# Will this change to a Trainium2 kernel pass its check?

The kernel runs 3 model parts in a row (gemma1b, dsv2, olmo1) on the 8 cores of one Trainium2 chip. It is written with Tile and Bass and kept as a source tree under src/, which a build step joins into one file. The check builds it, runs it in the instruction-level simulator with the race detector on, and compares the outputs with a reference. The source before the change passes.

## The change

~~~diff
--- a/src/schedule.py
+++ b/src/schedule.py
@@ -105,14 +105,15 @@
             fold.fold_tile(k, "wkv", i)
     for j in range(7):
         up(1, j)
+        if j > 3:
+            fold.fold_tile(k, "wq", j - 4)
     act_tables.use(k, "exp")
     for n, bank in enumerate((4, 5, 6, 7, 4, 5)):
         mlp.down_part(k, n // 3, n % 3, bank, n % 3 == 1)
-        for i in {0: (0, 1), 1: (2, 3), 3: (4, 5), 4: (6, 7)}.get(n, ()):
-            fold.fold_tile(k, "wq", i)
-    fold.fold_tile(k, "wq", 8)
+        fold.fold_tile(k, "wq", n + 3)
+    late(0), late(1)
     fold.fold_lift(k)
-    late(0), late(1), late(2)
+    late(2)
     finish.start(k, 0, 7)
     late(3)
     finish.end(k, 0, 4)
@@ -142,10 +143,13 @@
 def turn_keys(k, banks, *halves):
     for n in halves:
         o_keys.turn_half(k, n // 2, n % 2, banks[n % 2], n % 2 == 1)
-def stream_for_mlp(k):
-    for name, first in (("gate", 4), ("up", 0)):
-        for k0 in range(first, 16, 4):
-            d_inputs.load_up(k, name, k0, k0 + 4, k.m["yr", 0])
+def stream_for_mlp(k, part):
+    if part == 0:
+        for k0 in (4, 8, 12):
+            d_inputs.load_up(k, "gate", k0, k0 + 4, k.m["yr", 0])
+        return
+    for k0 in (0, 4, 8, 12):
+        d_inputs.load_up(k, "up", k0, k0 + 4, k.m["kvT", 1])
     d_inputs.load_down(k, k.m["folded"])
     k.m["kT free"] = k.m["up done", 2]
 def dsv2_attention(k):
@@ -157,40 +161,41 @@
     project.latents(k, 1, 4)
     project.rotate_keys(k, 1, 3)
     queries(k, 1, (5, 6, 7))
+    stream_for_mlp(k, 1)
     lift_half(k, 0, (4, 5, 2, 3))
     d_attend.scores(k, 0, 0, 6)
     d_attend.scores(k, 0, 1, 7)
     d_attend.softmax(k, 0, (6, 7))
-    lift_half(k, 1, (4, 5, 0, 1))
-    for chunk, free in ((0, k.m["query", 1, 1]), (1, k.m["query", 1, 1]), (2, [k.m["kn", 1, 1], k.m["d_v", 1]])):
-        o_inputs.load_keys(k, chunk, free)
+    warm(k, 6, 0)
     d_attend.turn_probs(k, 0, 0, 2)
     d_attend.turn_probs(k, 0, 1, 3)
     d_attend.mix(k, 0, 0, 6)
     d_attend.mix(k, 0, 1, 7)
+    lift_half(k, 1, (4, 5, 0, 1))
+    for chunk, free in ((0, k.m["query", 1, 1]), (1, k.m["query", 1, 1]), (2, [k.m["kn", 1, 1], k.m["d_v", 1]])):
+        o_inputs.load_keys(k, chunk, free)
     d_attend.scores(k, 1, 0, 4)
     d_attend.scores(k, 1, 1, 5)
     d_attend.softmax(k, 1, (4, 5))
-    turn_keys(k, (0, 1), 0)
     finish.start(k, 2, 0)
     finish.end(k, 2, 1)
     d_attend.turn_probs(k, 1, 0, 2)
     d_attend.turn_probs(k, 1, 1, 3)
     d_attend.mix(k, 1, 0, 6)
     d_attend.mix(k, 1, 1, 7)
-    turn_keys(k, (2, 3), 1, 2, 3)
     d_out.w_o(k, 0, 4)
     d_out.residual(k, 0, 4)
-    turn_keys(k, (6, 7), 4)
-    d_out.send(k, 0, 0)
+    turn_keys(k, (0, 1), 0)
+    d_out.send(k, 0, 2)
+    turn_keys(k, (0, 1), 1, 2, 3)
     d_out.w_o(k, 1, 5)
     for chunk in (3, 4, 5):
         o_inputs.load_keys(k, chunk, k.m["d_out", 1] if chunk == 3 else k.m["keys read", chunk - 4])
     d_out.residual(k, 1, 5)
+    turn_keys(k, (6, 7), 4)
+    d_out.send(k, 1, 2)
     turn_keys(k, (6, 7), 5)
-    d_out.send(k, 1, 1)
     finish.rows(k, 1, (2, 3))
-    warm(k, 6, 2)
     o_project.prepare(k)
     d_mlp.zero_rows(k)
 def stream_for_olmo1(k):
@@ -266,7 +271,7 @@
     gemma1b_out(k)
     stream_for_dsv2(k)
     gemma1b_mlp(k)
-    stream_for_mlp(k)
+    stream_for_mlp(k, 0)
     dsv2_attention(k)
     stream_for_olmo1(k)
     dsv2_mlp_and_olmo1(k)
~~~

## Review

This call reads src/schedule.py, as it stood before the change, from line 140: what is the full order of dsv2_attention and what follows it?

~~~text
$ cat -n src/schedule.py | sed -n '140,219p'
140	    lift.scale_keys(k, g, 0, a)
141	    lift.scale_keys(k, g, 1, b)
142	def turn_keys(k, banks, *halves):
143	    for n in halves:
144	        o_keys.turn_half(k, n // 2, n % 2, banks[n % 2], n % 2 == 1)
145	def stream_for_mlp(k):
146	    for name, first in (("gate", 4), ("up", 0)):
147	        for k0 in range(first, 16, 4):
148	            d_inputs.load_up(k, name, k0, k0 + 4, k.m["yr", 0])
149	    d_inputs.load_down(k, k.m["folded"])
150	    k.m["kT free"] = k.m["up done", 2]
151	def dsv2_attention(k):
152	    project.latents(k, 0, 4)
153	    project.rotate_keys(k, 0, 3)
154	    queries(k, 0, (5, 6, 7))
155	    gemma1b_down(k, 2)
156	    finish.rows(k, 0, (3, 4))
157	    project.latents(k, 1, 4)
158	    project.rotate_keys(k, 1, 3)
159	    queries(k, 1, (5, 6, 7))
160	    lift_half(k, 0, (4, 5, 2, 3))
161	    d_attend.scores(k, 0, 0, 6)
162	    d_attend.scores(k, 0, 1, 7)
163	    d_attend.softmax(k, 0, (6, 7))
164	    lift_half(k, 1, (4, 5, 0, 1))
165	    for chunk, free in ((0, k.m["query", 1, 1]), (1, k.m["query", 1, 1]), (2, [k.m["kn", 1, 1], k.m["d_v", 1]])):
166	        o_inputs.load_keys(k, chunk, free)
167	    d_attend.turn_probs(k, 0, 0, 2)
168	    d_attend.turn_probs(k, 0, 1, 3)
169	    d_attend.mix(k, 0, 0, 6)
170	    d_attend.mix(k, 0, 1, 7)
171	    d_attend.scores(k, 1, 0, 4)
172	    d_attend.scores(k, 1, 1, 5)
173	    d_attend.softmax(k, 1, (4, 5))
174	    turn_keys(k, (0, 1), 0)
175	    finish.start(k, 2, 0)
176	    finish.end(k, 2, 1)
177	    d_attend.turn_probs(k, 1, 0, 2)
178	    d_attend.turn_probs(k, 1, 1, 3)
179	    d_attend.mix(k, 1, 0, 6)
180	    d_attend.mix(k, 1, 1, 7)
181	    turn_keys(k, (2, 3), 1, 2, 3)
182	    d_out.w_o(k, 0, 4)
183	    d_out.residual(k, 0, 4)
184	    turn_keys(k, (6, 7), 4)
185	    d_out.send(k, 0, 0)
186	    d_out.w_o(k, 1, 5)
187	    for chunk in (3, 4, 5):
188	        o_inputs.load_keys(k, chunk, k.m["d_out", 1] if chunk == 3 else k.m["keys read", chunk - 4])
189	    d_out.residual(k, 1, 5)
190	    turn_keys(k, (6, 7), 5)
191	    d_out.send(k, 1, 1)
192	    finish.rows(k, 1, (2, 3))
193	    warm(k, 6, 2)
194	    o_project.prepare(k)
195	    d_mlp.zero_rows(k)
196	def stream_for_olmo1(k):
197	    for i in range(3):
198	        for k0 in (0, 8):
199	            o_inputs.load_projection(k, i, k0, k0 + 8, ())
200	    o_inputs.load_values(k, 2, k.m["keys read", 2])
201	def dsv2_mlp_and_olmo1(k):
202	    up = lambda g, j: d_mlp.up_tile(k, g, j, UP[j % 2])
203	    def down(g, *quads, banks=(0, 1, 2, 3)):
204	        for n in quads:
205	            d_mlp.down(k, g, n // 2, n % 2, banks[n], n % 2 == 1)
206	    d_out.token_scales(k, 0, 5)
207	    up(0, 0), up(0, 1), up(0, 2)
208	    d_out.token_scales(k, 1, 4)
209	    act_tables.use(k, "silu")
210	    up(0, 3), up(0, 4), up(0, 5)
211	    d_mlp.act(k, 0)
212	    up(1, 0)
213	    down(0, 0, 1, 2, 3, banks=(4, 5, 6, 7))
214	    turn_keys(k, (4, 5), 6, 7)
215	    o_inputs.load_values(k, 3, k.m["keys read", 3])
216	    up(1, 1)
217	    turn_keys(k, (4, 5), 8, 9)
218	    up(1, 2)
219	    d_mlp.finish(k, 0, 6)
~~~

Lines 151 to 195 of src/schedule.py gave the order of dsv2_attention; the inner functions remain unseen. This call looks in src: where are fold_tile, late_tile, load_up, load_down, start, end and send defined?

~~~text
$ grep -rnE 'def (fold_tile|fold_lift|late_tile|up_tile|down_part|load_up|load_down|load_keys|turn_half|send|start|end|rows|warm|w_o|residual|mix|turn_probs|scores|softmax|keys|values|load_tiles|latent_scales|latent_squares|prepare|zero_rows)\b' src
src/olmo1/inputs.py:3:def load_keys(k, chunk, after):
src/olmo1/project.py:4:def prepare(k):
src/olmo1/project.py:12:def send(k):
src/olmo1/attend.py:4:def scores(k, first, last, bank):
src/olmo1/attend.py:16:def softmax(k, bank, new_bank):
src/olmo1/attend.py:37:def turn_probs(k, bank, new_bank):
src/olmo1/attend.py:48:def mix(k, first, last, bank):
src/olmo1/out.py:3:def w_o(k, bank):
src/olmo1/out.py:12:def rows(k, bank):
src/olmo1/keys.py:3:def turn_half(k, chunk, part, bank, on_act):
src/gemma1b/inputs.py:23:def load_up(k, name, k0, k1, after=()):
src/gemma1b/inputs.py:26:def load_down(k, k0, k1, after=()):
src/gemma1b/mlp.py:4:def up_tile(k, g, j, banks):
src/gemma1b/mlp.py:17:def late_tile(k, g, j, banks):
src/gemma1b/mlp.py:39:def down_part(k, g, c, bank, on_act):
src/gemma1b/finish.py:7:def start(k, g, bank):
src/gemma1b/finish.py:12:def end(k, g, bank):
src/gemma1b/finish.py:19:def send(k, g, bank):
src/gemma1b/finish.py:27:def rows(k, g, banks):
src/gemma1b/attend.py:5:def scores(k, a, bank):
src/gemma1b/attend.py:13:def softmax(k, banks):
src/gemma1b/attend.py:17:def turn_probs(k, a, bank):
src/gemma1b/attend.py:26:def mix(k, bank):
src/gemma1b/qkv.py:13:def keys(k, kt):
src/gemma1b/qkv.py:21:def values(k, i):
src/gemma1b/out.py:5:def w_o(k, bank):
src/gemma1b/out.py:30:def residual(k, g, bank, y_bank):
src/common/finished.py:10:    def end(self):
src/common/warm.py:2:def warm(k, n, bank):
src/dsv2/inputs.py:15:def load_tiles(k, name, k0, k1, after=()):
src/dsv2/inputs.py:18:def load_up(k, name, k0, k1, after):
src/dsv2/inputs.py:25:def load_down(k, after):
src/dsv2/mlp.py:11:def zero_rows(k):
src/dsv2/mlp.py:16:def up_tile(k, g, j, banks):
src/dsv2/rows.py:2:def rows(k, tile, bank):
src/dsv2/fold.py:9:def fold_tile(k, what, j):
src/dsv2/fold.py:23:def fold_lift(k):
src/dsv2/lift.py:6:def latent_squares(k, g):
src/dsv2/lift.py:13:def keys(k, g, h, bank):
src/dsv2/lift.py:18:def latent_scales(k, g, bank):
(48 lines in all)
~~~

The last lines placed load_up and load_down in src/dsv2/inputs.py. A hazard that the change opens: the moved "up" loads now wait on kvT of group 1 instead of yr. What do the loads write and wait on?

~~~text
$ cat -n src/dsv2/inputs.py | sed -n '1,50p'
1	import concourse.bass as bass
2	from src.common.consts import Batch
3	from src.common.kit import BF
4	from src.common.stream import tiles
5	from src.dsv2.config import FF, HIDDEN, PAD
6	def load_small(k):
7	    batch = Batch(k, k.pool, "dsv2_small")
8	    for name in ("cos", "sin"):
9	        batch.load(k.sb.tiny(f"d_{name}", [128, 2, 32], BF)[:], k.ins[f"dsv2_{name}"].rearrange("(i p) c -> p i c", p=128))
10	    k.m["dsv2_small"] = batch.mark()
11	def load_kv(k, after=()):
12	    kv, raw = tiles(k.ins["dsv2_w_kv"], 0, 16), k.sb["d_wkv_raw"]
13	    k.m["d_wkv_raw"] = [k.stream.load(raw[:, :, 0:128], kv[:, :, bass.ds((k.sp_pid // 2) * 128, 128)], after),
14	                        k.stream.load(raw[:, :, 128:192], kv[:, :, 512:576])]
15	def load_tiles(k, name, k0, k1, after=()):
16	    out = {"w_q": "d_wq_raw", "w_lift": "d_lift", "w_o": "d_wo"}[name]
17	    k.m.setdefault(("loaded", out), []).append(k.stream.load(k.sb[out][:, k0:k1, :], tiles(k.ins[f"dsv2_{name}"], k0, k1), after))
18	def load_up(k, name, k0, k1, after):
19	    out = k.sb[f"d_{name}"][:, FF * k0 : FF * k1].rearrange("p (k c) -> p k c", c=FF)
20	    k.m.setdefault(f"d_{name}", []).append(k.stream.load(out, tiles(k.ins[f"dsv2_w_{name}"], k0, k1), after))
21	def pad(k, after):
22	    k.pool.wait(after)
23	    for name in ("d_gate", "d_up"):
24	        k.m["d_pad"] = k.pool.done(k.nc.gpsimd.memset(k.sb[name][:, 16 * FF : 16 * FF + PAD], 0.0))
25	def load_down(k, after):
26	    down, n = k.ins["dsv2_w_down"], HIDDEN[-1][1]
27	    k.pool.wait(after)
28	    for rows in (slice(32, 64), slice(64, 128)):
29	        k.pool.wait(k.pool.last)
30	        zeros = k.m["d_down zeros"] = k.pool.done(k.nc.gpsimd.memset(k.sb["d_down"][rows, 5, :], 0.0))
31	    for j in range(5):
32	        k.m.setdefault("d_down", []).append(k.stream.load(k.sb["d_down"][:, j : j + 1, :], tiles(down, j, j + 1), after))
33	    k.m["d_down"].append(k.stream.load(k.sb["d_down"][0:n, 5, :], down[640:684, :], zeros))
~~~

Lines 18 to 33 show that the loads write d_gate, d_up and d_down behind a mark passed in, and that load_down puts memsets on the pool queue. This call looks for those tiles and for the marks kvT, yr and folded: where are they placed, set and awaited?

~~~text
$ grep -rnE 'd_up"|d_gate"|d_down"|kvT|kT free|"yr"|"folded"|"up done"' src
src/olmo1/keys.py:12:    lane.wait(t, k.m["kT free"])
src/gemma1b/mlp.py:26:    k.m["up done", g] = t
src/gemma1b/finish.py:25:    k.m["yr", g] = k.exchange.gather(sb[f"yr{g}"].bitcast(I32)[:].rearrange("p r a b -> p r (a b)"), src.bitcast(I32)[:].rearrange("p a b -> p (a b)"),
src/schedule.py:148:            d_inputs.load_up(k, name, k0, k0 + 4, k.m["yr", 0])
src/schedule.py:149:    d_inputs.load_down(k, k.m["folded"])
src/schedule.py:150:    k.m["kT free"] = k.m["up done", 2]
src/dsv2/inputs.py:23:    for name in ("d_gate", "d_up"):
src/dsv2/inputs.py:30:        zeros = k.m["d_down zeros"] = k.pool.done(k.nc.gpsimd.memset(k.sb["d_down"][rows, 5, :], 0.0))
src/dsv2/inputs.py:32:        k.m.setdefault("d_down", []).append(k.stream.load(k.sb["d_down"][:, j : j + 1, :], tiles(down, j, j + 1), after))
src/dsv2/inputs.py:33:    k.m["d_down"].append(k.stream.load(k.sb["d_down"][0:n, 5, :], down[640:684, :], zeros))
src/dsv2/mlp.py:18:    for w, bank, out in (("d_gate", banks[0], sb["d_a"]), ("d_up", banks[1], sb[f"d_hid{g}"])):
src/dsv2/mlp.py:35:    k.pe.wait(k.m["d_down"], k.m["d_hid", g], k.banks.free[bank])
src/dsv2/mlp.py:39:            t = mm(k, y[:, s, :], sb["d_down"][:, j, 128 * m : 128 * m + 128], sb[f"d_hid{g}"][:, j, :], j == 0, j == 5, mark=j == 5)
src/dsv2/project.py:11:    k.pe.wait(k.m["yr", g], k.m["d_wkv"], k.banks.free[bank])
src/dsv2/project.py:16:    k.dve.wait(t, k.m["yr", g])
src/dsv2/project.py:19:    k.m["kvT", g] = k.exchange.gather(sb[f"kvT{g}"][:].rearrange("p (r t) -> p r t", r=8), sb[f"kv_src{g}"][:], "R p t -> S p R t", after=[e])
src/dsv2/project.py:26:    k.pe.wait(k.m["yr", g], k.m["d_wq"], k.banks.free[bank])
src/dsv2/project.py:30:    k.dve.wait(t, k.m["yr", g])
src/dsv2/plan.py:6:        ("d_down", [128, 6, 2048], BF))
src/dsv2/plan.py:8:    row("A", 0, ("d_gate", [128, 16 * FF + PAD], BF), ("d_up", [128, 16 * FF + PAD], BF))
src/dsv2/plan.py:10:             *((f"kvT{h}", [128, 512], BF) for h in (0, 1)), *((f"kv_src{h}", [128, 64], BF) for h in (0, 1)),
src/dsv2/fold.py:13:    dve.wait(k.m.get(f"d_{what}_raw"), k.m.get(("loaded", f"d_{what}_raw")), k.m["gains"], k.m.get("folded"))
src/dsv2/fold.py:22:    k.m["folded"] = k.m[f"d_{what}"] = a
src/dsv2/fold.py:42:    k.m["folded"] = t
src/dsv2/lift.py:5:    return k.sb[f"kvT{g}"][:, 128 * j : 128 * j + 128]
src/dsv2/lift.py:11:        lane.wait(k.m["kvT", g])
src/dsv2/lift.py:15:    k.pe.wait(k.m["kvT", g], k.m["d_lift"], k.banks.free[bank])
src/dsv2/lift.py:33:    k.pe.wait(k.m["kvT", g], k.m["d_lift"], k.banks.free[bank])
~~~

The grep named the rows in src/dsv2/plan.py at lines 6 and 8: d_gate and d_up stand in row A. This call reads the plan: which offsets do d_gate, d_up, d_down and neighbours have?

~~~text
$ cat -n src/dsv2/plan.py | sed -n '1,45p'
1	from src.common.kit import BF, F32
2	from src.dsv2.config import FF, GROUPS, PAD
3	def place(k):
4	    row = k.sb.row
5	    row("C", 0, ("d_wq", [128, 9, 384], BF), ("d_wkv", [128, 9, 192], BF), ("d_lift", [128, 4, 512], BF), ("d_wo", [128, 16, 256], BF),
6	        ("d_down", [128, 6, 2048], BF))
7	    row("C", 27264, ("d_wq_raw", [128, 16, 384], BF), ("d_wkv_raw", [128, 16, 192], BF))
8	    row("A", 0, ("d_gate", [128, 16 * FF + PAD], BF), ("d_up", [128, 16 * FF + PAD], BF))
9	    at = row("D", 43712, *((f"yr{h}", [128, 8, 11, 16], BF) for h in (0, 1)),
10	             *((f"kvT{h}", [128, 512], BF) for h in (0, 1)), *((f"kv_src{h}", [128, 64], BF) for h in (0, 1)),
11	             *((f"k_raw{h}", [128, 128], BF) for h in (0, 1)))
12	    at = row("D", at, ("qn", [128, 2, 256], BF), ("q_raw", [128, 256], BF), ("q_rot", [128, 256], BF), ("d_t1", [128, 128], F32),
13	        ("d_t2", [128, 128], F32), ("d_cosT", [128, 256], BF), ("d_sinT", [128, 256], BF), ("d_mix_src", [128, 2, 128], BF),
14	        ("k_rot", [128, 256], BF), ("kn", [128, 2, 256], BF), ("fold", [128, 384], F32))
15	    assert k.sb.at["fold"] == 58304 and at <= 60096
16	    row("D", 60096, ("x2", [128, 2, 256], F32))
17	    row("D", 0, ("lat_sq0", [128, 4, 128], BF), ("lat_r0", [128, 128], F32), ("d_prob0", [128, 2, 128], F32), ("d_probn0", [128, 2, 128], BF),
18	        ("d_probT0", [128, 2, 128], BF), ("d_v", [128, 2, 256], BF), ("d_mix0", [128, 8, 2, 128], BF))
19	    row("D", 8704, ("lat_sq1", [128, 4, 128], BF), ("lat_r1", [128, 128], F32), ("d_probn1", [128, 2, 256], BF), ("d_probT1", [128, 2, 256], BF))
20	    row("D", 13312, ("d_mix1", [128, 8, 2, 128], BF))
21	    row("D", 17408, ("xg1", [128, 8, 258], BF), ("d_prob1", [128, 2, 256], F32))
22	    row("D", 27136, ("xg0", [128, 8, 258], BF), ("xg_src", [128, 2, 258], BF))
23	    row("D", 12288, ("x2_sq", [128, 2, 256], BF))
24	    row("D", 0, ("r2", [128, 256], F32), ("d_a", [128, 6, 128], BF))
25	    row("D", 3584, ("y1_tok", [128, 2, 256], BF), *((f"d_hid{g}", [128, 6, n], BF) for g, (_, n) in enumerate(GROUPS)), ("y1b", [128, 2, 256], BF))
26	    row("D", 8704, *((f"d_y_src{g}", [128, 8, 2, n], BF) for g, (_, n) in enumerate(GROUPS)))
27	    for g, place_ in enumerate((58560, 43712, 32768)):
28	        row("D", place_, (f"d_y_dst{g}", [128, 8, 2, GROUPS[g][1]], BF))
29	    row("B", 24576, ("y1_all0", [128, 8, 256], BF), ("y1_all1", [128, 8, 256], BF))
~~~

Plan lines 5 to 29 place d_gate and d_up at A from offset 0 and d_down at C behind d_wo. This call lists the rows of the plan over src: which other tiles lie in A, B, C and D beside them?

~~~text
$ grep -rnE 'row\("|\("[a-z_A-Z0-9]+", \[|tiny\(|FF =|PAD =|HIDDEN =|GROUPS =' src
src/olmo1/inputs.py:12:    k.m.setdefault("o_v", []).append(k.stream.load(out, k.ins["olmo1_v_past"][b : b + CHUNK, h, :, :].rearrange("b s e -> s b e"), after))
src/olmo1/project.py:6:    temp = sb.tiny("o_rot_t", [128, 128], F32)
src/olmo1/project.py:10:    k.m["o_rot"] = stt(dve, sb.tiny("o_rot", [128, 128], BF)[:], k.c["swap128"], k.g["sin"], temp[:], ALU.mult, ALU.add)
src/olmo1/project.py:11:    k.m["ones_f"] = k.pool.done(k.nc.gpsimd.memset(sb.tiny("ones_f", [128, 1], F32)[:], 1.0))
src/olmo1/project.py:30:    scale = sb.tiny("o_scale", [128, 48], F32)
src/olmo1/plan.py:4:    row("B", 0, ("o_kT", [128, 96, 128], BF), ("o_w", [128, 16, 768], BF))
src/olmo1/plan.py:5:    row("B", 24576 + 8192, ("y2_all", [48, 8, 256], BF))
src/olmo1/plan.py:6:    row("C", 0, ("o_keys", [128, 4, 16, 128], BF))
src/olmo1/plan.py:7:    at = row("C", 0, ("o_v0", [128, 64, 128], BF), ("y1T", [128, 8, 2, 48], BF), ("o_c", [128, 16, 48], BF), ("o_sq", [128, 16, 48], BF),
src/olmo1/plan.py:8:             ("o_mix", [128, 8, 2, 48], BF))
src/olmo1/plan.py:10:    row("D", 36864, ("o_v1", [128, 16, 128], BF))
src/olmo1/plan.py:11:    at = row("D", 46272, ("o_v2", [128, 16, 128], BF), ("o_wo", [128, 16, 256], BF))
src/olmo1/plan.py:13:    at = row("D", 40960, ("o_e", [96, 128], F32), ("o_p", [96, 128], BF), ("o_pT", [128, 96], BF), ("o_qk", [128, 4, 48], BF),
src/olmo1/plan.py:14:             ("o_vT", [128, 96], F32), ("o_q", [128, 96], BF), ("o_qxk", [128, 96], F32))
src/olmo1/plan.py:16:    row("D", 25600, ("o_cg", [128, 16, 48], BF))
src/olmo1/plan.py:17:    row("D", 31232, ("o_s", [128, 96], F32))
src/olmo1/attend.py:19:    top, e_new, total, w = (sb.tiny(f"o_{n}", [PAIRS, 1], F32) for n in ("top", "e_new", "total", "w_new"))
src/olmo1/out.py:9:    y2 = sb.tiny("y2b", [128, 2, 48], BF)
src/olmo1/out.py:13:    tok = k.sb.tiny("y2_tok", [48, 256], BF)
src/olmo1/keys.py:14:    k.m.setdefault("o_kT", []).append(e)
src/main.py:30:    nc.sync.dma_start(out=outs[1][0:128, :], in_=row("y1_all0"))
src/main.py:31:    nc.sync.dma_start(out=outs[2][:, :], in_=row("y2_all"))
src/main.py:32:    nc.sync.dma_start(out=outs[1][128:256, :], in_=row("y1_all1"))
src/gemma1b/config.py:1:TOKENS, D, HEAD, FF = 384, 1152, 256, 864
src/gemma1b/config.py:7:HIDDEN = [(128 * j, min(128, FF - 128 * j)) for j in range(7)]
src/gemma1b/config.py:8:PAD = 128 * 7 - FF
src/gemma1b/inputs.py:29:        k.m.setdefault("w_down", []).append(k.stream.load(k.sb["w_down"][:, k0:full, :], tiles(down, k0, full), after))
src/gemma1b/inputs.py:31:        k.m.setdefault("w_down", []).append(k.stream.load(k.sb["w_down"][0:n, 6, :], down[768:864, :], after))
src/gemma1b/turn_x.py:17:    k.m.setdefault("xT", []).append(e)
src/gemma1b/turn_x.py:21:        sb.tiny("x_ssq", [128, 3], F32)
src/gemma1b/turn_x.py:30:    k.m.setdefault("x_ssq", []).append(a)
src/gemma1b/turn_x.py:33:    w, r, ew = (sb.tiny(n, [128, 3], F32) for n in ("x_w", "x_r", "x_ew"))
src/gemma1b/plan.py:6:    row("A", 0, ("x_tok", [128, 3, 1152], BF), ("xT", [128, 9, 384], BF), ("w_k", [128, 9, 256], BF), ("w_v", [128, 9, 256], BF),
src/gemma1b/plan.py:7:        ("w_q", [128, 9, 256], BF), ("w_o", [128, 8, 1152], BF))
src/gemma1b/plan.py:8:    row("B", 0, ("w_gate", [128, KT * FF + PAD], BF), ("w_up", [128, KT * FF + PAD], BF), ("w_down", [128, 7, 1152], BF))
src/gemma1b/plan.py:9:    row("C", 22656, ("junk", [128, 3, 1152], BF), ("x48", [48, 1152], BF))
src/gemma1b/plan.py:10:    at = row("D", 0, ("mask", [128, 2, 384], BF), ("cos", [128, 3, 128], BF), ("sin", [128, 3, 128], BF), ("head_gains", [1, 512], BF),
src/gemma1b/plan.py:11:             ("ck", [128, 3, 256], F32), ("sk", [128, 3, 256], F32), ("cq", [128, 2, 256], F32), ("sq", [128, 2, 256], F32),
src/gemma1b/plan.py:12:             ("kT", [128, 2, 384], BF), ("qT", [128, 2, 192], BF), ("v", [128, 3, 256], BF), ("t1", [128, 2, 256], F32),
src/gemma1b/plan.py:13:             ("t2", [128, 2, 256], F32), ("kr", [128, 2, 256], BF), ("prob", [128, 2, 384], F32), ("probn", [128, 2, 384], BF),
(94 lines in all)
~~~

The 40 printed lines place o_kT at B 0, o_keys at C 0 and gemma1b tiles in D from 0, but rows were cut off after line 13 of src/gemma1b/plan.py. Hazard added: d_mix0 now leaves before lift_half 1, so a remote core may still be busy. What gemma1b tiles lie in D?

~~~text
$ cat -n src/gemma1b/plan.py | sed -n '1,45p'
1	from src.common.kit import BF, F32
2	from src.gemma1b.config import EACH, FF, GROUPS, KT, OWN, PAD
3	BLOCK = 8704
4	def place(k):
5	    row = k.sb.row
6	    row("A", 0, ("x_tok", [128, 3, 1152], BF), ("xT", [128, 9, 384], BF), ("w_k", [128, 9, 256], BF), ("w_v", [128, 9, 256], BF),
7	        ("w_q", [128, 9, 256], BF), ("w_o", [128, 8, 1152], BF))
8	    row("B", 0, ("w_gate", [128, KT * FF + PAD], BF), ("w_up", [128, KT * FF + PAD], BF), ("w_down", [128, 7, 1152], BF))
9	    row("C", 22656, ("junk", [128, 3, 1152], BF), ("x48", [48, 1152], BF))
10	    at = row("D", 0, ("mask", [128, 2, 384], BF), ("cos", [128, 3, 128], BF), ("sin", [128, 3, 128], BF), ("head_gains", [1, 512], BF),
11	             ("ck", [128, 3, 256], F32), ("sk", [128, 3, 256], F32), ("cq", [128, 2, 256], F32), ("sq", [128, 2, 256], F32),
12	             ("kT", [128, 2, 384], BF), ("qT", [128, 2, 192], BF), ("v", [128, 3, 256], BF), ("t1", [128, 2, 256], F32),
13	             ("t2", [128, 2, 256], F32), ("kr", [128, 2, 256], BF), ("prob", [128, 2, 384], F32), ("probn", [128, 2, 384], BF),
14	             ("probT", [128, 3, 192], BF))
15	    at = row("D", at, ("mix_src", [128, 8, 2, 24], BF), ("mix", [128, 8, 2, 24], BF), ("cos_q", [128, 2, 128], BF), ("sin_q", [128, 2, 128], BF))
16	    assert at <= 32768
17	    at = row("D", 32768, ("xo", [128, KT, OWN], BF), ("x1", [128, KT, OWN], F32))
18	    for slot in (0, 1):
19	        at = row("D", at, (f"nsq{slot}", [128, KT, EACH], BF), (f"yg{slot}", [128, KT, EACH], F32), (f"x1g{slot}", [128, KT, EACH], F32))
20	    for g in range(GROUPS):
21	        at = row("D", at, (f"h_src{g}", [128, KT, EACH], BF), (f"yr_src{g}", [128, KT + 2, EACH], BF))
22	    at = row("D", at, ("y0_tok", [16, 1152], BF))
23	    assert at <= 43712
24	    for g in range(GROUPS):
25	        row("D", BLOCK * g, (f"hT{g}", [128, 8, KT, EACH], BF), (f"hid{g}", [128, 7, 128], BF), (f"y_src{g}", [128, 8, KT, EACH], BF),
26	            (f"y_dst{g}", [128, 8, KT, EACH], BF))
27	    row("D", BLOCK * 2 + 2304 + 1792, ("gate2", [128, 7, 128], BF))
28	    row("D", BLOCK * GROUPS, ("act1", [128, 2, 128], BF))
~~~

The plan puts y_src0 and y_dst0 at D 4096 to 8704, under d_mix0 at 4608, and y_src2 from 21504 under d_prob1 at 21536; hT2 and hid2 lie under xg1. For the moved loads, src/dsv2/inputs.py imports src/common/stream.py at line 4. This call reads that file: how does a slot of the ring get reused, and on which queue does each load wait?

~~~text
$ cat -n src/common/stream.py | sed -n '1,30p'
1	from src.common.lanes import Mark
2	def tiles(dram, k0, k1, p=128):
3	    return dram[p * k0 : p * k1, :].rearrange("(k p) c -> p k c", p=p)
4	class Stream:
5	    def __init__(self, k, depth=16):
6	        self.k, self.depth, self.count = k, depth, 0
7	        self.ring = [k.tc.alloc_semaphore(f"stream{i}") for i in range(depth)]
8	    def load(self, out, in_, after=()):
9	        sp = self.k.sp
10	        sp.wait(after)
11	        turn, slot = divmod(self.count, self.depth)
12	        self.count += 1
13	        if turn:
14	            sp.wait(Mark(self.ring[slot], 16 * turn))
15	        sp.eng.dma_start(out=out, in_=in_).then_inc(self.ring[slot], 16)
16	        return Mark(self.ring[slot], 16 * (turn + 1))
~~~

The stream waits in sp order. What is open includes overwriting of D on a remote core. The next reading is src/dsv2/attend.py: what does mix wait for?

~~~text
$ cat -n src/dsv2/attend.py | sed -n '1,70p'
1	from src.common.ops import act_copy, copy, mm, turn
2	from src.common.softmax import row_softmax
3	from src.dsv2.config import SCALE
4	def scores(k, g, h, bank):
5	    sb, rot, keys, q = k.sb, slice(64 * h, 64 * h + 64), 128 * (g + 1), slice(128 * g, 128 * g + 128)
6	    k.pe.wait([(k.m["kn", i, h], k.m["k_rot", i]) for i in range(g + 1)], k.m["query", g, h], k.m["q_rot", g], k.banks.free[bank])
7	    s = k.banks.acc(bank, 128, keys)
8	    mm(k, s, sb["qn"][:, h, q], sb["kn"][:, h, 0:keys], True, False)
9	    mm(k, s, sb["q_rot"][rot, q], sb["k_rot"][rot, 0:keys], False, False)
10	    t = mm(k, s[:, keys - 128 : keys], k.c["ident"], k.c["tri"], False, True, mark=True)
11	    k.m["d_scores", g, h] = (s, t, sb[f"d_prob{g}"][:, h, :], sb[f"d_probn{g}"][:, h, :])
12	def softmax(k, g, banks):
13	    k.act.wait(k.m["y", 2].read if g else None)
14	    done, reads = row_softmax(k, f"d{g}", [k.m["d_scores", g, 0], k.m["d_scores", g, 1]], SCALE)
15	    for h in (0, 1):
16	        k.m["d_prob", g, h], k.banks.free[banks[h]] = done[h], reads[h]
17	def turn_probs(k, g, h, bank):
18	    sb = k.sb
19	    k.pe.wait(k.m["d_prob", g, h], k.banks.free[bank])
20	    for b in range(g + 1):
21	        t = turn(k, k.banks.turn(bank, 128, 128, 128 * b), sb[f"d_probn{g}"][:, h, 128 * b : 128 * b + 128], k.c["ident"], mark=b == g)
22	    k.dve.wait(t)
23	    k.m["d_probT", g, h] = k.banks.free[bank] = copy(k.dve, sb[f"d_probT{g}"][:, h, :], k.banks.turn(bank, 128, 128 * (g + 1)))
24	def mix(k, g, h, bank):
25	    sb, out = k.sb, k.banks.acc(bank, 128, 128)
26	    k.pe.wait(k.m["d_probT", g, h], [k.m["d_v", i] for i in range(g + 1)], k.banks.free[bank])
27	    for b in range(g + 1):
28	        t = mm(k, out, sb["d_v"][:, b, 128 * h : 128 * h + 128], sb[f"d_probT{g}"][:, h, 128 * b : 128 * b + 128], b == 0, b == g, mark=b == g)
29	    k.act.wait(t, k.m["d_mix", 0].read if g else None)
30	    e = k.banks.free[bank] = act_copy(k, sb["d_mix_src"][:, h, :], out)
31	    if h:
32	        k.m["d_mix", g] = k.exchange.gather(sb[f"d_mix{g}"][:], sb["d_mix_src"][:], "R p h t -> S p R h t", after=[e, k.m["y0b", 2] if g else None])
~~~

Lines 13 and 29 to 32 hold explicit waits: softmax of group 1 on the y 2 read, mix of group 1 on d_mix 0 read and y0b 2; mix of group 0 waits for d_probT and d_v 0. This call reads src/gemma1b/finish.py: what do start, end and send wait for, and which mark is y0b?

~~~text
$ cat -n src/gemma1b/finish.py | sed -n '1,45p'
1	from src.common.kit import ALU, F32, I32
2	from src.common.norms import squares, token_scale
3	from src.common.ops import act_copy, tt, turn
4	from src.gemma1b.config import EACH, KT
5	from src.gemma1b.mlp import total
6	from src.gemma1b.out import norm_end, norm_start, own
7	def start(k, g, bank):
8	    y, ready = total(k, g, bank)
9	    k.banks.free[bank] = norm_start(k, g, y, ready, k.g["g_m2"])
10	def y0_of(k, g):
11	    return k.sb[f"yr_src{g}"][:, 0:9, :]
12	def end(k, g, bank):
13	    sb, y = k.sb, y0_of(k, g)
14	    a = norm_end(k, g, bank)
15	    k.dve.wait(a)
16	    k.m["y0b", g] = k.m["norm free", g % 2] = tt(k.dve, y, sb[f"yg{g % 2}"][:], sb["x1"][:, :, own(g)], ALU.add)
17	    if g < 2:
18	        k.m["y0 sq", g] = squares(k, y, k.m["y0b", g], sb[f"nsq{g % 2}"][:])
19	def send(k, g, bank):
20	    sb, src = k.sb, k.sb[f"yr_src{g}"]
21	    ones = [sb["twos"][:] if kt < 7 else sb["ones"][:] for kt in range(KT)]
22	    ready = [k.m["y0 sq", g], k.m["twos"]]
23	    scale = src.bitcast(F32)[:].rearrange("p a b -> p (a b)")[:, 72:88]
24	    a = k.m["norm free", g % 2] = token_scale(k, sb[f"nsq{g % 2}"][:], ready, scale, 2048, bank, ones)
25	    k.m["yr", g] = k.exchange.gather(sb[f"yr{g}"].bitcast(I32)[:].rearrange("p r a b -> p r (a b)"), src.bitcast(I32)[:].rearrange("p a b -> p (a b)"),
26	                                      "R p f -> S p R f", after=[a, k.m["y0b", g]])
27	def rows(k, g, banks):
28	    sb, done, before = k.sb, [], k.m.get("y0 read")
29	    k.pe.wait(k.m["y0b", g])
30	    for b, k0, k1 in ((banks[0], 0, 5), (banks[1], 5, 9)):
31	        k.pe.wait(k.banks.free[b])
32	        for kt in range(k0, k1):
33	            t = turn(k, k.banks.turn(b, EACH, 128, 128 * (kt - k0)), y0_of(k, g)[:, kt, :], k.c["ident"], mark=kt == k1 - 1)
34	        k.act.wait(t, before)
35	        e = k.banks.free[b] = act_copy(k, sb["y0_tok"][:, 128 * k0 : 128 * k1], k.banks.turn(b, EACH, 128 * (k1 - k0)))
36	        done.append(e)
37	    k.m["y0_rows", g] = k.exchange.gather(k.out_rows[g][:, :, :], sb["y0_tok"][:], "R p f -> S R p f", after=done)
38	    k.m["y0 read"] = k.m["y0_rows", g].read
~~~

Line 16 sets y0b in end, and start takes total from src/gemma1b/mlp.py, imported at line 5. This call reads that file: what does total read, and when is up done set?

~~~text
$ cat -n src/gemma1b/mlp.py | sed -n '1,60p'
1	from src.common.kit import ACT, ALU
2	from src.common.ops import act_copy, activate, copy, mm, tt
3	from src.gemma1b.config import EACH, FF, HIDDEN, KT
4	def up_tile(k, g, j, banks):
5	    sb, pe, (h0, size), slot = k.sb, k.pe, HIDDEN[j], j % 2
6	    for w, bank in zip(("w_gate", "w_up"), banks):
7	        pe.wait(k.m["hT", g], k.m[w], k.m["pad"], k.banks.free[bank])
8	        for kt in range(KT):
9	            t = mm(k, k.banks.acc(bank, 128, 128), sb[w][:, FF * kt + h0 : FF * kt + h0 + 128], sb[f"hT{g}"][:, :, kt, :],
10	                   kt == 0, kt == KT - 1, mark=kt == KT - 1)
11	        if w == "w_gate":
12	            k.act.wait(t, k.m.get(("act1 free", slot)))
13	            a = k.banks.free[bank] = activate(k, sb["act1"][0:size, slot, :], k.banks.acc(bank, size, 128), ACT.Gelu_apprx_tanh)
14	    k.dve.wait(a, t)
15	    e = tt(k.dve, sb[f"hid{g}"][0:size, j, :], sb["act1"][0:size, slot, :], k.banks.acc(banks[1], size, 128), ALU.mult)
16	    k.banks.free[banks[1]] = k.m["act1 free", slot] = k.m["hid", g, j] = e
17	def late_tile(k, g, j, banks):
18	    sb, (h0, size) = k.sb, HIDDEN[j]
19	    for w, bank, out in (("w_gate", banks[0], sb["gate2"]), ("w_up", banks[1], sb[f"hid{g}"])):
20	        k.pe.wait(k.m["hT", g], k.banks.free[bank])
21	        for kt in range(KT):
22	            t = mm(k, k.banks.acc(bank, 128, 128), sb[w][:, FF * kt + h0 : FF * kt + h0 + 128], sb[f"hT{g}"][:, :, kt, :],
23	                   kt == 0, kt == KT - 1, mark=kt == KT - 1)
24	        k.dve.wait(t)
25	        k.m["late", g] = k.banks.free[bank] = copy(k.dve, out[0:size, j, :], k.banks.acc(bank, size, 128))
26	    k.m["up done", g] = t
27	def late_act(k, g):
28	    sb, size = k.sb, HIDDEN[-1][1]
29	    parts = ((slice(0, 128), slice(0, 6)), (slice(0, size), slice(6, 7)))
30	    k.act.wait(k.m["late", g])
31	    for rows, tiles in parts:
32	        a = activate(k, sb["gate2"][rows, tiles, :], sb["gate2"][rows, tiles, :], ACT.Gelu_apprx_tanh)
33	    k.dve.wait(a)
34	    for rows, tiles in parts:
35	        hid = sb[f"hid{g}"][rows, tiles, :]
36	        e = tt(k.dve, hid, sb["gate2"][rows, tiles, :], hid, ALU.mult)
37	    for j in range(len(HIDDEN)):
38	        k.m["hid", g, j] = e
39	def down_part(k, g, c, bank, on_act):
40	    sb, pe = k.sb, k.pe
41	    y = k.banks.acc(bank, 128, 384).rearrange("p (m s t) -> p m s t", m=3, s=8)
42	    pe.wait(k.m["w_down"], k.banks.free[bank])
43	    for m in range(3 * c, 3 * c + 3):
44	        for j, (_, size) in enumerate(HIDDEN):
45	            pe.wait(k.m["hid", g, j])
46	            t = mm(k, k.banks.acc(bank, 128, 128, 128 * (m - 3 * c)), sb["w_down"][0:size, j, 128 * m : 128 * m + 128], sb[f"hid{g}"][0:size, j, :],
47	                   j == 0, j == 6, mark=j == 6)
48	    lane = k.act if on_act else k.dve
49	    lane.wait(t)
50	    out = sb[f"y_src{g}"][:, :, 3 * c : 3 * c + 3, :].rearrange("p s m t -> p m s t")
51	    e = k.banks.free[bank] = act_copy(k, out, y) if on_act else copy(k.dve, out, y)
52	    k.m["y part", g, c] = e
53	    if c == 2:
54	        k.m["down", g] = t
55	        k.m["y", g] = k.exchange.scatter(sb[f"y_dst{g}"][:], sb[f"y_src{g}"][:], "R p S k t -> S p R k t", after=[k.m["y part", g, i] for i in range(3)])
56	def total(k, g, bank):
57	    y = k.banks.acc(bank, 128, KT * EACH)
58	    k.pe.wait(k.m["y", g], k.banks.free[bank])
59	    for r in range(8):
60	        t = mm(k, y, k.c["ident"], k.sb[f"y_dst{g}"][:, r, :, :], r == 0, r == 7, mark=r == 7)
~~~

The printed lines show total reading y_dst and late_tile marking up done from its w_up matmul. This call reads src/dsv2/project.py: where is yr awaited, and what e precedes the kvT gather?

~~~text
$ cat -n src/dsv2/project.py | sed -n '1,60p'
1	import concourse.bass as bass
2	from src.common.kit import ALU, F32
3	from src.common.ops import mm, tt
4	from src.dsv2.config import YT
5	def y_of(k, g):
6	    return k.sb[f"yr{g}"][:, :, 0:9, :]
7	def r_of(k, g):
8	    return k.sb[f"yr{g}"].bitcast(F32)[:].rearrange("p r a b -> p r (a b)")[:, :, 72:88]
9	def latents(k, g, bank):
10	    sb, out, y = k.sb, k.banks.acc(bank, 128, 192), y_of(k, g)
11	    k.pe.wait(k.m["yr", g], k.m["d_wkv"], k.banks.free[bank])
12	    for kt in range(YT):
13	        mm(k, out[:, 0:64], sb["d_wkv"][:, kt, 0:128], y[:, bass.ds(k.pe_parity * 4, 4), kt, :], kt == 0, kt == YT - 1)
14	    for kt in range(YT):
15	        t = mm(k, out[:, 64:192], sb["d_wkv"][:, kt, 64:192], y[:, :, kt, :], kt == 0, kt == YT - 1, mark=kt == YT - 1)
16	    k.dve.wait(t, k.m["yr", g])
17	    quarter = lambda a: a.rearrange("p (a b) -> p a b", a=4)
18	    e = tt(k.dve, quarter(sb[f"kv_src{g}"][:]), quarter(out[:, 0:64]), r_of(k, g)[:, bass.ds(k.dve_pid % 2 * 4, 4), :], ALU.mult)
19	    k.m["kvT", g] = k.exchange.gather(sb[f"kvT{g}"][:].rearrange("p (r t) -> p r t", r=8), sb[f"kv_src{g}"][:], "R p t -> S p R t", after=[e])
20	    every = lambda a: a.rearrange("p (a b) -> p a b", a=8)
21	    k.m["k_raw", g] = k.banks.free[bank] = tt(k.dve, every(sb[f"k_raw{g}"][64:128, :]), every(out[64:128, 64:192]), r_of(k, g)[64:128], ALU.mult)
22	def _cols(g):
23	    return slice(128 * g, 128 * g + 128)
24	def query_tile(k, g, part, bank):
25	    sb = k.sb
26	    k.pe.wait(k.m["yr", g], k.m["d_wq"], k.banks.free[bank])
27	    for kt in range(YT):
28	        t = mm(k, k.banks.acc(bank, 128, 128), sb["d_wq"][:, kt, 128 * part : 128 * part + 128], y_of(k, g)[:, :, kt, :],
29	               kt == 0, kt == YT - 1, mark=kt == YT - 1)
30	    k.dve.wait(t, k.m["yr", g])
31	    out = sb["q_raw"][:, _cols(g)] if part == 2 else sb["qn"][:, part, _cols(g)]
32	    by_core = lambda a: a.rearrange("p (a b) -> p a b", a=8)
33	    e = tt(k.dve, by_core(out), by_core(k.banks.acc(bank, 128, 128)), r_of(k, g), ALU.mult)
34	    k.m["query", g, part] = k.banks.free[bank] = e
35	def _rotate(k, out, raw, ready, bank, g, swap, twice=None):
36	    sb, dve, acc = k.sb, k.dve, k.banks.acc(bank, 128, 256)
37	    k.pe.wait(ready, k.m["consts"], k.banks.free[bank])
38	    t = mm(k, acc[:, 0:128], swap, raw, True, True, mark=twice is None)
39	    if twice is not None:
40	        t = mm(k, acc[:, 128:256], twice, raw, True, True, mark=True)
41	        raw = acc[:, 128:256]
42	    dve.wait(t, k.m["d_tables"], k.m.get("d_t free"))
43	    tt(dve, sb["d_t1"][:], raw, sb["d_cosT"][:, _cols(g)], ALU.mult)
44	    b = k.banks.free[bank] = tt(dve, sb["d_t2"][:], acc[:, 0:128], sb["d_sinT"][:, _cols(g)], ALU.mult)
45	    dve.wait(b)
46	    k.m["d_t free"] = tt(dve, out, sb["d_t1"][:], sb["d_t2"][:], ALU.add)
47	    return k.m["d_t free"]
48	def rotate_queries(k, g, bank):
49	    k.m["q_rot", g] = _rotate(k, k.sb["q_rot"][:, _cols(g)], k.sb["q_raw"][:, _cols(g)], k.m["query", g, 2], bank, g, k.c["swap64"])
50	def rotate_keys(k, g, bank):
51	    rows = slice(64, 128)
52	    raw = k.sb[f"k_raw{g}"][rows, :]
53	    k.m["k_rot", g] = _rotate(k, k.sb["k_rot"][:, _cols(g)], raw, k.m["k_raw", g], bank, g, k.c["swap_twice"][rows, :], k.c["twice"][rows, :])
~~~

No hazard of those worked through on the printed lines is found open.

## Verdict

1. Fold tiles 0-2 follow up(1,4..6), tiles 3-8 the six down parts. fold.py line 13 still orders the tiles; d_wq keeps tile 8's mark.
2. The d_up loads waited for yr 0, now also for kvT 1. sp still meets yr 0 at the gate loads, so nothing is lost. d_down keeps folded; load order is unchanged. kvT 1 is sent earlier in program order (project.py line 19): no cycle.
3. Heaviest risk: d_mix0 may now leave before kvT 1 arrives, perhaps while a remote core runs down(2). It lands on D 4608-8704, over y_src0 and y_dst0 (4096-8704). yr 0, awaited in latents, comes from each core after its total had read y_dst0. hid2 and y_src2 start at 19712 and 21504. d_v ends at 4608. Closed.
4. d_prob1 over y_src2: attend.py line 13 still waits for the y 2 read. d_mix_src: line 29 waits for the d_mix 0 read.
5. It comes out clean.

Forecast: passes.

## The check

~~~text
tile_stack_gemma1b_dsv2_olmo1.py: 42 modules, 1585 lines
Relative error of output 0 in the simulator: 4.993e-03
Relative error of output 1 in the simulator: 6.618e-03
Relative error of output 2 in the simulator: 7.546e-03
1 passed
~~~

## What the pass rests on

The check passed, with relative errors of 4.993e-03, 6.618e-03 and 7.546e-03. The wait of o_keys chunk 2 on kn 1 1 and d_v 1 guards d_lift, which the moved lift_half of group 1 reads later. This call looks in lib for the lines that define RaceCondition.

~~~text
$ grep -rnE 'RaceCondition|race_detect|detect_race|potentially conflicting|vector.?clock' lib/concourse
(library or docs, not printed)
~~~

How accesses are compared was not shown. This try takes the marks kn 1 1 and d_v 1 from the load of o_keys chunk 2. Does the race detector then object to d_lift?

The change moves lift_half of group 1 behind mix of group 0. Chunk 2 of o_keys fills C 8192 to 12288, and d_lift lies at C 10368 to 14464, so the load overwrites weights that PE reads in lift.keys and lift.values. The marks kn 1 1 and d_v 1 follow those matmuls and hold back the load on sp. With query 1 1 in their place, which comes before lift_half, nothing orders the DMA write with the PE reads, and the kernel should fail with a data race.

~~~diff
--- a/src/schedule.py
+++ b/src/schedule.py
@@ -172,7 +172,7 @@
     d_attend.mix(k, 0, 0, 6)
     d_attend.mix(k, 0, 1, 7)
     lift_half(k, 1, (4, 5, 0, 1))
-    for chunk, free in ((0, k.m["query", 1, 1]), (1, k.m["query", 1, 1]), (2, [k.m["kn", 1, 1], k.m["d_v", 1]])):
+    for chunk, free in ((0, k.m["query", 1, 1]), (1, k.m["query", 1, 1]), (2, k.m["query", 1, 1])):
         o_inputs.load_keys(k, chunk, free)
     d_attend.scores(k, 1, 0, 4)
     d_attend.scores(k, 1, 1, 5)
~~~

The build should succeed; the run should end in a data race: RaceCondition between the DMA write of o_keys chunk 2 on the sp queue and the PE matmul reads of d_lift in lift.keys or lift.values.

~~~text
tile_stack_gemma1b_dsv2_olmo1.py: 42 modules, 1585 lines
E   concourse.bass_interp.WorkerRaceCondition: Worker process crashed during simulation: 1 (exit code 1), 2 (exit code 1), 5 (exit code 1), 6 (exit code 1), 7 (exit code 1), 8 (exit code 1)
E   Worker 1 raised bass_rust.RaceCondition: Single-core race (core 0)
E   WRITE(timed_kernel/o_keys_219) without proper synchronization with prior op READ(timed_kernel/d_lift_157) which is PE instruction #1061, but this WRITE is only synchronized with PE instructions through #1023. The current op is SDMA packets on HWDGE queue of SP (qSPDynamicHW) engines 0,1,2,3,4,5,6,7,8,9,10,11,12,13,14,15 (#43 on engine 0).
E   Prior Instruction I-2223 :  PE Matmult wait:S[arrived12]>=16 out=[dt.float32@bank4_set:[[512, 128], [1, 128]]] in=[dt.bfloat16@timed_kernel/kvT1_167_set:[[512, 128], [1, 128]], dt.bfloat16@timed_kernel/d_lift_157_set:[[2048, 128], [1, 128]]] start_tensor_calc=True stop_tensor_calc=False tile_size=(128, 128) tile_position=(0, 0)  layer=timed_kernel
E   Current Instruction I-2268 :  SP DMACopy wait:S[stream11]>=32 out=[dt.bfloat16@timed_kernel/o_keys_219_set+4096:[[8192, 128], [128, 16], [1, 128]]] in=[dt.bfloat16@olmo1_k_past_set+1048576:[[128, 128], [32768, 16], [1, 128]]] queue=qSPDynamicHW mode=Copy oob_is_err=True cce_op=AluOpType.bypass single_packet=False ant_dge_precooked=True  update:S[stream11]+=16 layer=timed_kernel
E   Prior READ AP: PhysicalAccessPattern(ap=[[2048, 128], [1, 128]], offset=0, dtype=dt.bfloat16, dynamic_ap_info=None, memref='timed_kernel/d_lift_157', memsetref='timed_kernel/d_lift_157_set', shape_register=None, bass_ap=None)
E   Current WRITE AP: PhysicalAccessPattern(ap=[[8192, 128], [128, 16], [1, 128]], offset=4096, dtype=dt.bfloat16, dynamic_ap_info=None, memref='timed_kernel/o_keys_219', memsetref='timed_kernel/o_keys_219_set', shape_register=None, bass_ap=None)
E   Shadow view of prior READ:1193
E   Shadow view of current WRITE:1297
E   Prior Instruction Traceback:
E     File "test_sim_stack_gemma1b_dsv2_olmo1.py", line 1161, in test_tile_stack_gemma1b_dsv2_olmo1
E       _rtest()
E     File "test_sim_stack_gemma1b_dsv2_olmo1.py", line 867, in test_tile_stack_gemma1b_dsv2_olmo1
E       _ret = tile_stack_gemma1b_dsv2_olmo1_kernel(tc, ins, outs)
E     File "src/main.py:25, in tile_stack_gemma1b_dsv2_olmo1_kernel
E       schedule__run(k)
E     File "src/schedule.py:275, in schedule__run
E       schedule__dsv2_attention(k)
E     File "src/schedule.py:174, in schedule__dsv2_attention
E       schedule__lift_half(k, 1, (4, 5, 0, 1))
E     File "src/schedule.py:137, in schedule__lift_half
E       dsv2_lift__keys(k, g, 0, a)
E     File "src/dsv2/lift.py:17, in dsv2_lift__keys
E       k.m["lifted", g, h] = common_ops__mm(k, k.banks.acc(bank, 128, 128), w[:, j, h, 0:128], dsv2_lift___latents(k, g, j), j == 0, j == 3, mark=j == 3)
E     File "src/common/ops.py:3, in common_ops__mm
E       inst = k.nc.tensor.matmul(out, lhsT=lhsT, rhs=rhs, start=start, stop=stop)
E   Current Instruction Traceback:
E     File "test_sim_stack_gemma1b_dsv2_olmo1.py", line 1161, in test_tile_stack_gemma1b_dsv2_olmo1
E       _rtest()
E     File "test_sim_stack_gemma1b_dsv2_olmo1.py", line 867, in test_tile_stack_gemma1b_dsv2_olmo1
E       _ret = tile_stack_gemma1b_dsv2_olmo1_kernel(tc, ins, outs)
E     File "src/main.py:25, in tile_stack_gemma1b_dsv2_olmo1_kernel
E       schedule__run(k)
E     File "src/schedule.py:275, in schedule__run
E       schedule__dsv2_attention(k)
E     File "src/schedule.py:176, in schedule__dsv2_attention
E       olmo1_inputs__load_keys(k, chunk, free)
E     File "src/olmo1/inputs.py:5, in olmo1_inputs__load_keys
E       k.m["keys", chunk] = k.stream.load(k.sb["o_keys"][:, chunk % olmo1_config__PLACES], k.ins["olmo1_k_past"][b : b + olmo1_config__CHUNK, h, :, :].rearrange("b s e -> s b e"), after)
E     File "src/common/stream.py:15, in load
E       sp.eng.dma_start(out=out, in_=in_).then_inc(self.ring[slot], 16)
E   caused by RuntimeError: in instruction I-2268: OpDebugInfo(OpDebugInfoData { op_name: None, tensorizer_id: None, filename: Some("tile_stack_gemma1b_dsv2_olmo1.py"), lineno: Some(144), bass_funcname: Some("common_stream__Stream.load"), kernel_name: Some("test_tile_stack_gemma1b_dsv2_olmo1:timed_kernel"), 
E   (The other workers' errors are in this exception's `raised`, and on stderr.)
1 failed
~~~

## Why

In src/schedule.py the change moves lift_half of group 1 and the loads of o_keys chunks 0 to 2 behind mix of group 0; the load of chunk 2 still follows lift_half and keeps its wait on kn 1 1 and d_v 1. Chunk 2 fills C 8192 to 12288, over the start of d_lift at 10368. With query 1 1 in place of those marks, the run raised RaceCondition: the o_keys write on the SP queue against the d_lift read in lift.keys, PE instruction #1061, with synchronization only through #1023. The runs do not isolate the earlier d_mix0, the later d_up loads, the fold order or the bank choices.

The load over d_lift held with its wait on kn 1 1 and d_v 1, and raced with a wait on query 1 1, set before group 1's lift.

Read before the verdict: src/schedule.py:140-219, src/dsv2/inputs.py:1-50, src/dsv2/plan.py:1-45, src/gemma1b/plan.py:1-45, src/common/stream.py:1-30, src/dsv2/attend.py:1-70, src/gemma1b/finish.py:1-45, src/gemma1b/mlp.py:1-60, src/dsv2/project.py:1-60.
